# Will this change to a Trainium2 kernel pass its check?

The kernel runs 3 model parts in a row (persimmon, moonl, qwen317) on the 8 cores of one Trainium2 chip. It is written with Tile and Bass and kept as a source tree under src/, which a build step joins into one file. The check builds it, runs it in the instruction-level simulator with the race detector on, and compares the outputs with a reference. The source before the change passes.

## The change

~~~diff
--- a/src/persimmon/norm_in.py
+++ b/src/persimmon/norm_in.py
@@ -41,11 +41,12 @@
         for _ in range(n):
             last = job.pe.matmul(bank.f32, x[:, :128], x[:, :512], start=True, stop=True)
         self.warmed = job.P.tick(last)
-    def stats(self, t):
-        job, room, x = self.job, self.rooms.next(), getattr(self.job.mem, f"input{t}")
+    def stats(self, t, parts=range(4)):
+        job, x = self.job, getattr(self.job.mem, f"input{t}")
+        room = self.rooms.next() if parts.start == 0 else self.tile[t][1]
         job.touch(room.t, x)
         hold(job.dve, job.x_marks[t], room.free)
-        self.tile[t] = x, room, part_stats(job, [(i, x[:, 512 * i : 512 * i + 512]) for i in range(4)], room.t[:])
+        self.tile[t] = x, room, part_stats(job, [(i, x[:, 512 * i : 512 * i + 512]) for i in parts], room.t[:])
     def root(self, t):
         x, room, last = self.tile[t]
         self.job.touch(room.t)
--- a/src/persimmon/opening.py
+++ b/src/persimmon/opening.py
@@ -16,11 +16,12 @@
         plan.load_norm_columns(job, columns)
         tables.load_identity(job)
         plan.load_projections(job, 0)
-        tables.load(job)
+        plan.load_rows(job, self.rows)
         plan.load_tile(job, 1)
         plan.load_projections(job, 1)
+        tables.load(job)
         plan.load_tile(job, 2)
-        plan.load_rows(job, self.rows, self.angles)
+        plan.load_angles(job, self.angles)
         plan.load_own_rows(job, 0, batches[0])
         self.own = [[b.landed()] for b in batches]
         norms.constants(job)
@@ -36,21 +37,16 @@
         norm_in.columns(job, columns.landed())
         self.entry.norm(0)
         self.enter(0)
-        tables.cast_rest(job)
+        spread_rows(job, self.rows.landed(), self.angles.landed(), self.banks(2))
         measured = norm_in.measure_own(job, self.own[1])
-        self.entry.stats(1)
+        self.entry.stats(1, range(0, 2))
         normed = norm_in.norm_own(job, measured)
-        self.entry.root(1)
-        self.entry.norm(1)
-        self.entry.warm(m.banks[5], 7)
+        self.entry.stats(1, range(2, 4))
+        self.entry.warm(m.banks[1], 5)
         self.part(0, range(0, 8))
         job.touch(m.firstT1)
         marks, _ = norm_in.flip(job, m.normed1, norm_in.ROWS, m.firstT1, normed, m.banks[4:6])
         job.result([m.firstT1], marks)
-    def spread(self, vectors):
-        tables.vectors(self.job, vectors)
-        spread_rows(self.job, self.rows.landed(), self.angles.landed(), self.banks(2))
-        turn_tables(self.job)
     def arrange(self):
         marks = norm_in.arrange(self.job)
         plan.load_weights(self.job, marks[-2:])
@@ -73,20 +69,25 @@
         self.entry.flip(t, self.mem.banks[6:8])
     def projections(self, vectors):
         e = self.entry
+        turn_tables(self.job)
+        e.root(1)
+        tables.cast_rest(self.job)
+        self.part(0, range(8, 16))
+        e.norm(1)
+        self.enter(1)
+        tables.vectors(self.job, vectors)
         e.stats(2)
-        self.part(0, range(8, 16))
-        self.enter(1)
-        self.spread(vectors)
+        self.part(1, range(0, 8))
+        self.begin(0)
         e.root(2)
         e.norm(2)
-        self.begin(0)
-        self.part(1, range(0, 8))
+        self.part(1, range(8, 16))
         self.enter(2)
-        self.part(1, range(8, 16))
         self.measure(0)
         self.begin(1)
+        self.part(2, range(0, 8))
         self.finish(0)
-        self.part(2, range(0, 12))
+        self.part(2, range(8, 12))
         self.flip(0, 7)
         self.part(2, range(12, 16))
         self.arrange()
--- a/src/persimmon/plan.py
+++ b/src/persimmon/plan.py
@@ -90,15 +90,17 @@
     for j, n in enumerate("qkv"):
         w = job.ins[f"persimmon_w_{n}"].rearrange("(p k) c -> p k c", k=16)
         job.wqkv_marks[part].append(job.stream.load(m.wqkv[:, j, ks, :], w[:, ks, :]))
-def load_rows(job, batch, angles):
+def load_rows(job, batch):
     m, ins, at = job.mem, job.ins, 0
-    job.touch(m.small_rows, m.angles)
+    job.touch(m.small_rows)
     for n in ("b_q", "b_k", "b_v", "g_qn", "g_kn"):
         src = ins[f"persimmon_{n}"].rearrange("(o c) -> o c", o=1)
         batch.load(m.small_rows[:, at : at + src.shape[1]], src)
         at += src.shape[1]
+def load_angles(job, batch):
+    job.touch(job.mem.angles)
     for j, n in enumerate(("cos", "sin")):
-        angles.load(m.angles[:, j], ins[f"persimmon_{n}"].rearrange("(t p) c -> p t c", p=128))
+        batch.load(job.mem.angles[:, j], job.ins[f"persimmon_{n}"].rearrange("(t p) c -> p t c", p=128))
 def load_weights(job, after):
     m, ins, load = job.mem, job.ins, job.stream.load
     job.touch(m.wo, m.wup, m.wdn1)
--- a/src/persimmon/rotate.py
+++ b/src/persimmon/rotate.py
@@ -14,13 +14,12 @@
     hold(pe, job.ones_ready, landed, *(b.free for b in banks))
     pe.matmul(banks[0].f32, m.ones[:1, :], m.small_rows[:, :512], start=True, stop=True)
     full = job.P.tick(pe.matmul(banks[1].f32[:, :384], m.ones[:1, :], m.small_rows[:, 512:], start=True, stop=True))
-    hold(job.dve, full)
-    banks[0].free = job.V.tick(job.dve.tensor_copy(m.qkv_bias[:, :512], banks[0].f32))
     hold(job.act, full)
+    gains = m.head_gain[:].rearrange("p j e -> p (j e)")
+    job.act.activation(gains, banks[1].f32[:, 256:384], Act.Copy)
     job.act.activation(m.qkv_bias[:, 512:], banks[1].f32[:, :256], Act.Copy)
-    gains = m.head_gain[:].rearrange("p j e -> p (j e)")
-    banks[1].free = job.A.tick(job.act.activation(gains, banks[1].f32[:, 256:384], Act.Copy))
-    job.spread_marks = [banks[0].free, banks[1].free]
+    banks[0].free = banks[1].free = job.A.tick(job.act.activation(m.qkv_bias[:, :512], banks[0].f32, Act.Copy))
+    job.spread_marks = [banks[0].free]
     job.angles_landed = angles_landed
 def tables(job):
     m, pool, G = job.mem, job.pool, job.G
~~~

## Review

The diff reorders src/persimmon/opening.py: loads, the spread of small rows into banks(2), stats(1) in two halves, and warm moved from banks[5] to banks[1]. In which order do the calls stand, and which banks does each name?

~~~text
$ cat -n src/persimmon/opening.py | sed -n '1,80p'
1	from src.common import norms, tables
2	from src.common.stream import Batch
3	from src.persimmon import norm_in, plan
4	from src.persimmon.qkv import project
5	from src.persimmon.rotate import Rotation, clear, ones, spread_rows
6	from src.persimmon.rotate import tables as turn_tables
7	class Opening:
8	    def __init__(self, job):
9	        m = self.mem = job.mem
10	        self.job, job.x_marks, job.wqkv_marks = job, [], [[], []]
11	        batches = [Batch(job, engine, f"own_rows{half}") for half, engine in enumerate((job.sp, job.act))]
12	        columns, self.rows, self.angles = (Batch(job, job.sp, f"{n}_landed") for n in ("columns", "rows", "angles"))
13	        job.act.preload_act_table_set("natural_log_exp_and_others")
14	        plan.load_own_rows(job, 1, batches[1])
15	        plan.load_tile(job, 0)
16	        plan.load_norm_columns(job, columns)
17	        tables.load_identity(job)
18	        plan.load_projections(job, 0)
19	        tables.load(job)
20	        plan.load_tile(job, 1)
21	        plan.load_projections(job, 1)
22	        plan.load_tile(job, 2)
23	        plan.load_rows(job, self.rows, self.angles)
24	        plan.load_own_rows(job, 0, batches[0])
25	        self.own = [[b.landed()] for b in batches]
26	        norms.constants(job)
27	        ones(job)
28	        job.v_marks, job.qkT_marks = [None] * 6, [None] * 6
29	        clear(job)
30	        self.entry, self.rotation, self.sets, self.full = norm_in.Entry(job), Rotation(job), {}, {}
31	        self.flipped = self.entry.flipped
32	        self.entry.warm(m.banks[7], 8)
33	        self.entry.stats(0)
34	        self.entry.root(0)
35	        tables.cast(job)
36	        norm_in.columns(job, columns.landed())
37	        self.entry.norm(0)
38	        self.enter(0)
39	        tables.cast_rest(job)
40	        measured = norm_in.measure_own(job, self.own[1])
41	        self.entry.stats(1)
42	        normed = norm_in.norm_own(job, measured)
43	        self.entry.root(1)
44	        self.entry.norm(1)
45	        self.entry.warm(m.banks[5], 7)
46	        self.part(0, range(0, 8))
47	        job.touch(m.firstT1)
48	        marks, _ = norm_in.flip(job, m.normed1, norm_in.ROWS, m.firstT1, normed, m.banks[4:6])
49	        job.result([m.firstT1], marks)
50	    def spread(self, vectors):
51	        tables.vectors(self.job, vectors)
52	        spread_rows(self.job, self.rows.landed(), self.angles.landed(), self.banks(2))
53	        turn_tables(self.job)
54	    def arrange(self):
55	        marks = norm_in.arrange(self.job)
56	        plan.load_weights(self.job, marks[-2:])
57	        self.flipped.update(dict.fromkeys(range(3, 6), marks))
58	    def banks(self, t):
59	        return (self.mem.banks[t], self.mem.banks[3 + t]) if t < 3 else (self.mem.banks[1], self.mem.banks[3])
60	    def part(self, t, blocks):
61	        self.full[t] = project(self.job, t, self.flipped[t], *self.banks(t), blocks)
62	    def quarter(self, t, i):
63	        self.part(t, range(4 * i, 4 * i + 4))
64	    def begin(self, t):
65	        self.sets[t] = self.rotation.begin(t, self.full[t], *self.banks(t))
66	    def measure(self, t):
67	        self.rotation.measure(self.sets[t])
68	    def finish(self, t):
69	        self.rotation.finish(self.sets[t])
70	    def flip(self, t, bank):
71	        self.rotation.flip(t, self.sets[t], self.mem.banks[bank])
72	    def enter(self, t):
73	        self.entry.flip(t, self.mem.banks[6:8])
74	    def projections(self, vectors):
75	        e = self.entry
76	        e.stats(2)
77	        self.part(0, range(8, 16))
78	        self.enter(1)
79	        self.spread(vectors)
80	        e.root(2)
~~~

The file gives banks(2) as banks 2 and 5 (lines 58-59), the own-row flip on banks 4 and 5 (line 48), and warm on bank 5 before line 46. The diff also changes src/persimmon/norm_in.py. How do stats, root, norm, warm and flip wait, and what decides a room's release?

~~~text
$ cat -n src/persimmon/norm_in.py | sed -n '1,80p'
1	from concourse import mybir
2	from src.common.flip import flip_rows
3	from src.common.norms import layer_stats, part_stats
4	from src.common.order import Ring, Slot, hold
5	from src.persimmon.config import BLOCKS, EPS
6	Op, Act = mybir.AluOpType, mybir.ActivationFunctionType
7	ROWS = 48
8	ON_ACT = (2, 5, 8, 11, 14)
9	def columns(job, landed):
10	    m = job.mem
11	    job.touch(m.norm_cols16, m.norm_cols)
12	    hold(job.dve, landed)
13	    job.norm_cols_ready = job.V.tick(job.dve.tensor_copy(m.norm_cols[:], m.norm_cols16[:]))
14	def measure_own(job, arrived):
15	    m, x = job.mem, job.mem.rows1[:ROWS, :]
16	    job.touch(m.rows1, m.room)
17	    hold(job.dve, *arrived)
18	    last = part_stats(job, [(i, x[:, 512 * i : 512 * i + 512]) for i in range(4)], m.room[:ROWS, :])
19	    return layer_stats(job, last, EPS, m.room[:ROWS, :])
20	def norm_own(job, measured):
21	    m, (mean, scale, ready) = job.mem, measured
22	    job.touch(m.rows1, m.normed1, m.room)
23	    hold(job.dve, ready)
24	    return job.V.tick(job.dve.tensor_scalar(m.normed1[:], m.rows1[:ROWS, :], mean, scale, Op.subtract, Op.mult))
25	def flip(job, src, rows, out, normed, banks, each=None):
26	    m = job.mem
27	    job.touch(src, m.norm_cols)
28	    hold(job.dve, job.norm_cols_ready)
29	    hold(job.act, job.norm_cols_ready)
30	    block = lambda k: src[:].rearrange("p (c k) -> p k c", k=BLOCKS)[:, k, :]
31	    gain, bias = m.norm_cols[:, 0, :], m.norm_cols[:, 1, :]
32	    return flip_rows(job, block, rows, BLOCKS, banks, out, gain, bias, (normed, job.tables_ready), room=m.first_room, each=each)
33	class Entry:
34	    def __init__(self, job):
35	        m = job.mem
36	        self.job, self.rooms, self.tile, self.flipped = job, Ring([Slot(m.room2), Slot(m.room_b)]), {}, {}
37	    def warm(self, bank, n):
38	        job, x = self.job, self.job.mem.input0
39	        job.touch(x, bank.pair)
40	        hold(job.pe, job.x_marks[0])
41	        for _ in range(n):
42	            last = job.pe.matmul(bank.f32, x[:, :128], x[:, :512], start=True, stop=True)
43	        self.warmed = job.P.tick(last)
44	    def stats(self, t):
45	        job, room, x = self.job, self.rooms.next(), getattr(self.job.mem, f"input{t}")
46	        job.touch(room.t, x)
47	        hold(job.dve, job.x_marks[t], room.free)
48	        self.tile[t] = x, room, part_stats(job, [(i, x[:, 512 * i : 512 * i + 512]) for i in range(4)], room.t[:])
49	    def root(self, t):
50	        x, room, last = self.tile[t]
51	        self.job.touch(room.t)
52	        self.tile[t] = x, room, layer_stats(self.job, last, EPS, room.t[:])
53	    def norm(self, t):
54	        job, dve = self.job, self.job.dve
55	        x, room, (mean, scale, ready) = self.tile[t]
56	        job.touch(x, room.t)
57	        hold(dve, ready, self.warmed)
58	        room.free = job.V.tick(dve.tensor_scalar(x[:], x[:], mean, scale, Op.subtract, Op.mult))
59	    def flip(self, t, banks):
60	        job, (x, room, _) = self.job, self.tile[t]
61	        job.touch(job.mem.hT)
62	        out = job.mem.hT[:, :, 128 * t : 128 * t + 128]
63	        self.flipped[t] = []
64	        flip(job, x, 128, out, room.free, banks, self.flipped[t])
65	def arrange(job):
66	    m, marks = job.mem, []
67	    src = m.first1
68	    job.touch(m.hT)
69	    for k in range(BLOCKS):
70	        dst = m.hT[:, k, 384:].rearrange("p (t r i) -> p r t i", t=3, r=8)
71	        part = src[:, :, k, :].rearrange("p r (t i) -> p r t i", i=16)
72	        if k in ON_ACT:
73	            marks.append(job.A.tick(job.act.activation(dst, part, Act.Copy)))
74	        else:
75	            marks.append(job.V.tick(job.dve.tensor_copy(dst, part)))
76	    job.result([src], [marks[-1], marks[-2]])
77	    return marks
~~~

Lines 37-43 show that warm holds x_marks[0] and no bank.free, and lines 44-58 show that a room is released in norm. Those lines do not show how part_stats places partial sums when called twice. Where are part_stats, layer_stats, room2, room_b, spread_marks, angles_landed, cast_rest and the table functions defined and used?

~~~text
$ grep -rnE 'def (part_stats|layer_stats|flip_rows|hold|cast|cast_rest|vectors|load|load_identity|project|spread_rows|ones|constants)\b|spread_marks|angles_landed|ones_ready|rest_ready|tables_ready|room_b\b|room2\b|\.projections\(' src
src/qwen317/project.py:6:def project(job, bank):
src/common/flip.py:4:def flip_rows(job, block, rows, blocks, banks, out, gain, bias=None, wait=(), keep=slice(None), room=None, each=None):
src/common/warm.py:5:        hold(job.pe, job.tables_ready, bank.free)
src/common/stream.py:6:    def load(self, dst, src, after=()):
src/common/stream.py:17:    def load(self, dst, src):
src/common/tables.py:10:def load(job):
src/common/tables.py:20:def load_identity(job):
src/common/tables.py:24:def cast(job):
src/common/tables.py:28:    job.tables_ready = job.V.tick(job.dve.tensor_copy(m.table16[:, :P], m.table32[:, :P]))
src/common/tables.py:31:def cast_rest(job):
src/common/tables.py:33:    job.tables_ready = job.V.tick(job.dve.tensor_copy(job.mem.table16[:, P:], job.mem.table32[:, P:]))
src/common/tables.py:41:def vectors(job, names):
src/common/tables.py:54:    hold(job.pe, job.tables_ready, job.vec_landed, bank.free)
src/common/order.py:19:def hold(engine, *marks):
src/common/columns.py:32:    hold(pe, ready, job.ones_ready, bank.free)
src/common/norms.py:5:def constants(job):
src/common/norms.py:17:def part_stats(job, parts, room):
src/common/norms.py:21:def layer_stats(job, last, eps, room, first=0):
src/persimmon/norm_in.py:32:    return flip_rows(job, block, rows, BLOCKS, banks, out, gain, bias, (normed, job.tables_ready), room=m.first_room, each=each)
src/persimmon/norm_in.py:36:        self.job, self.rooms, self.tile, self.flipped = job, Ring([Slot(m.room2), Slot(m.room_b)]), {}, {}
src/persimmon/plan.py:46:    put("room_b", (128, 32), F32, 180416, (0, 0))
src/persimmon/plan.py:76:    put("room2", (128, 32), F32, 210656, (0, 11))
src/persimmon/program.py:17:        first.projections(vectors)
src/persimmon/rotate.py:8:def ones(job):
src/persimmon/rotate.py:10:    job.ones_ready = job.V.tick(job.dve.memset(job.mem.ones[:], 1.0))
src/persimmon/rotate.py:11:def spread_rows(job, landed, angles_landed, banks):
src/persimmon/rotate.py:14:    hold(pe, job.ones_ready, landed, *(b.free for b in banks))
src/persimmon/rotate.py:23:    job.spread_marks = [banks[0].free, banks[1].free]
src/persimmon/rotate.py:24:    job.angles_landed = angles_landed
src/persimmon/rotate.py:28:    hold(pool, *job.spread_marks, job.angles_landed)
src/persimmon/rotate.py:63:        hold(dve, full, s.squared, s.summed, *job.spread_marks)
src/persimmon/qkv.py:3:def project(job, t, flipped, qk_bank, v_bank, blocks=range(BLOCKS)):
src/build.py:158:def load(name):
~~~

The grep places both part_stats and layer_stats in src/common/norms.py at lines 17 and 21, and spread_marks in src/persimmon/rotate.py at lines 23, 28 and 63; room2 and room_b lie at different offsets in plan.py. Does part_stats write by absolute index i, so that two halves fill one room, and which engines does layer_stats use?

~~~text
$ cat -n src/common/norms.py | sed -n '1,45p'
1	from concourse import mybir
2	from src.common.order import hold
3	Act = mybir.ActivationFunctionType
4	EPS = {1e-5: 0, 1e-6: 1}
5	def constants(job):
6	    job.touch(job.mem.eps)
7	    for eps, at in EPS.items():
8	        job.eps_ready = job.V.tick(job.dve.memset(job.mem.eps[:, at : at + 1], eps))
9	def inverse_root(job, out, src, scale, eps, ready, first=0):
10	    act, A = job.act, job.A
11	    job.touch(job.mem.eps)
12	    hold(act, ready, job.eps_ready)
13	    bias = job.mem.eps[first : first + out.shape[0], EPS[eps] : EPS[eps] + 1]
14	    last = A.tick(act.activation(out, src, Act.Ln, bias=bias, scale=scale))
15	    hold(act, last)
16	    return A.tick(act.activation(out, out, Act.Exp, scale=-0.5))
17	def part_stats(job, parts, room):
18	    for i, part in parts:
19	        last = job.V.tick(job.dve.bn_stats(room[:, 6 * i : 6 * i + 6], part))
20	    return last
21	def layer_stats(job, last, eps, room, first=0):
22	    dve, V = job.dve, job.V
23	    hold(dve, last)
24	    last = V.tick(dve.bn_aggr(room[:, 24:26], room[:, :24]))
25	    return room[:, 24:25], room[:, 26:27], inverse_root(job, room[:, 26:27], room[:, 25:26], 1.0, eps, last, first)
~~~

The same grep places spread_rows in src/persimmon/rotate.py at line 11 and the readers of spread_marks at lines 28 and 63. The diff moves the bias copy from DVE to ACT and leaves one mark. Which engines read qkv_bias, head_gain and the two banks, and which marks do they hold?

~~~text
$ cat -n src/persimmon/rotate.py | sed -n '1,80p'
1	from concourse import mybir
2	from src.common.norms import inverse_root
3	from src.common.order import Ring, hold
4	from src.persimmon.config import EPS, HEAD, SCALE, TILES, TURN
5	Op, Act = mybir.AluOpType, mybir.ActivationFunctionType
6	AX = mybir.AxisListType
7	PARTS = ((slice(0, TURN), slice(TURN, 2 * TURN), -1.0), (slice(TURN, 2 * TURN), slice(0, TURN), 1.0))
8	def ones(job):
9	    job.touch(job.mem.ones)
10	    job.ones_ready = job.V.tick(job.dve.memset(job.mem.ones[:], 1.0))
11	def spread_rows(job, landed, angles_landed, banks):
12	    m, pe = job.mem, job.pe
13	    job.touch(m.ones, m.small_rows, m.qkv_bias, m.head_gain, *(b.pair for b in banks))
14	    hold(pe, job.ones_ready, landed, *(b.free for b in banks))
15	    pe.matmul(banks[0].f32, m.ones[:1, :], m.small_rows[:, :512], start=True, stop=True)
16	    full = job.P.tick(pe.matmul(banks[1].f32[:, :384], m.ones[:1, :], m.small_rows[:, 512:], start=True, stop=True))
17	    hold(job.dve, full)
18	    banks[0].free = job.V.tick(job.dve.tensor_copy(m.qkv_bias[:, :512], banks[0].f32))
19	    hold(job.act, full)
20	    job.act.activation(m.qkv_bias[:, 512:], banks[1].f32[:, :256], Act.Copy)
21	    gains = m.head_gain[:].rearrange("p j e -> p (j e)")
22	    banks[1].free = job.A.tick(job.act.activation(gains, banks[1].f32[:, 256:384], Act.Copy))
23	    job.spread_marks = [banks[0].free, banks[1].free]
24	    job.angles_landed = angles_landed
25	def tables(job):
26	    m, pool, G = job.mem, job.pool, job.G
27	    job.touch(m.turn_a, m.turn_b, m.angles, m.head_gain)
28	    hold(pool, *job.spread_marks, job.angles_landed)
29	    cos, sin = m.angles[:, 0], m.angles[:, 1]
30	    for j, scale in ((0, SCALE), (1, 1.0)):
31	        every = lambda cut: m.head_gain[:, j, cut].unsqueeze(1).broadcast_to([128, TILES, cut.stop - cut.start])
32	        rest = slice(2 * TURN, HEAD)
33	        for to, other, sign in PARTS:
34	            pool.tensor_tensor(m.turn_a[:, :, j, to], cos, every(to), Op.mult)
35	            last = G.tick(pool.tensor_tensor(m.turn_b[:, :, j, to], sin, every(other), Op.mult))
36	            hold(pool, last)
37	            last = G.tick(pool.tensor_scalar(m.turn_b[:, :, j, to], m.turn_b[:, :, j, to], sign * scale, None, Op.mult))
38	        last = G.tick(pool.tensor_copy(m.turn_a[:, :, j, rest], every(rest)))
39	        if scale != 1.0:
40	            hold(pool, last)
41	            last = G.tick(pool.tensor_scalar(m.turn_a[:, :, j, :], m.turn_a[:, :, j, :], scale, None, Op.mult))
42	    job.turn_ready = last
43	def clear(job):
44	    m = job.mem
45	    job.touch(m.qz)
46	    for half in range(2):
47	        other = slice(64 - 64 * half, 128 - 64 * half)
48	        job.q_cleared = job.G.tick(job.pool.memset(m.qz[other, half::2, :], 0.0))
49	        hold(job.pool, job.q_cleared)
50	class Scratch:
51	    def __init__(self, m, i):
52	        self.qk, self.turned, self.squares = (getattr(m, f"{n}{i}") for n in ("qk", "turned", "squares"))
53	        self.crossed, self.qkr, self.sums = (getattr(m, f"{n}{i}") for n in ("crossed", "qkr", "qk_sums"))
54	        self.squared = self.reduced = self.summed = self.flipped = self.ready = None
55	class Rotation:
56	    def __init__(self, job):
57	        self.job, self.sets = job, Ring([Scratch(job.mem, i) for i in range(2)])
58	    def begin(self, t, full, qk_bank, v_bank):
59	        job, m, s = self.job, self.job.mem, self.sets.next()
60	        dve, act, pool = job.dve, job.act, job.pool
61	        job.touch(m.qkv_bias, m.v, m.turn_a, m.turn_b, qk_bank.pair, v_bank.pair)
62	        job.touch(s.qk, s.turned, s.squares, s.crossed)
63	        hold(dve, full, s.squared, s.summed, *job.spread_marks)
64	        flat = s.qk[:].rearrange("p h e -> p (h e)")
65	        qk = qk_bank.free = job.V.tick(dve.tensor_tensor(flat, qk_bank.f32, m.qkv_bias[:, :512], Op.add))
66	        hold(act, qk, s.reduced)
67	        s.squared = job.A.tick(act.activation(s.squares[:], s.qk[:], Act.Square))
68	        v_bank.free = job.V.tick(dve.tensor_tensor(m.v[:, t, :], v_bank.f32[:, :256], m.qkv_bias[:, 512:], Op.add))
69	        job.v_marks[t] = v_bank.free
70	        four = lambda ap: ap.rearrange("p (j h) e -> p j h e", j=2)
71	        spread = lambda ap: ap.unsqueeze(2).broadcast_to([128, 2, 4, ap.shape[-1]])
72	        hold(pool, qk, job.turn_ready, s.ready)
73	        turned = job.G.tick(pool.tensor_tensor(four(s.turned[:]), four(s.qk[:]), spread(m.turn_a[:, t]), Op.mult))
74	        for to, other, _ in PARTS:
75	            crossed = four(s.crossed[:, :, to])
76	            last = job.G.tick(pool.tensor_tensor(crossed, four(s.qk[:, :, other]), spread(m.turn_b[:, t, :, to]), Op.mult))
77	        hold(pool, turned, last)
78	        both = s.turned[:, :, : 2 * TURN]
79	        s.summed = job.G.tick(pool.tensor_tensor(both, both, s.crossed[:], Op.add))
80	        return s
~~~

The same grep places load, cast, cast_rest and vectors in src/common/tables.py between lines 10 and 54. The diff delays load and cast_rest, and cast_rest sets tables_ready. Which DMA marks do cast and cast_rest hold, and what does vectors need from cast_rest and from its bank?

~~~text
$ cat -n src/common/tables.py | sed -n '1,75p'
1	import numpy as np
2	from src.common.arena import BF16, F32
3	from src.common.order import hold
4	from src.common.stream import Batch
5	P = 128
6	OUT_OF_SIGHT = -1e30
7	SEL = 80
8	SWAP = 2 * P + 2 * SEL + 16
9	OWN = SWAP + P
10	def load(job):
11	    table = np.zeros((P, OWN + 48), np.float32)
12	    table[:, P : 2 * P] = np.where(np.arange(P)[:, None] >= np.arange(P)[None, :], 0.0, OUT_OF_SIGHT)
13	    table[np.arange(P), 2 * P + SEL + np.arange(P) % 16] = 1.0
14	    table[np.arange(P), SWAP + (np.arange(P) ^ 32)] = 1.0
15	    table[:48, OWN:], table[48, OWN:] = np.eye(48), 1.0
16	    source = job.nc.inline_tensor(table[:, P:], name="tables")
17	    batch = Batch(job, job.sp, "tables_landed")
18	    batch.load(job.mem.table32[:, P:], source[:, :])
19	    job.table_landed = batch.landed()
20	def load_identity(job):
21	    batch = Batch(job, job.sp, "identity_landed")
22	    batch.load(job.mem.table32[:, :P], job.nc.inline_tensor(np.eye(P, dtype=np.float32), name="identity")[:, :])
23	    job.identity_landed = batch.landed()
24	def cast(job):
25	    m = job.mem
26	    job.touch(m.table32, m.table16)
27	    hold(job.dve, job.identity_landed)
28	    job.tables_ready = job.V.tick(job.dve.tensor_copy(m.table16[:, :P], m.table32[:, :P]))
29	    job.ident = m.table16[:, :P]
30	    job.causal = m.table16[:, P : 2 * P]
31	def cast_rest(job):
32	    hold(job.dve, job.table_landed)
33	    job.tables_ready = job.V.tick(job.dve.tensor_copy(job.mem.table16[:, P:], job.mem.table32[:, P:]))
34	def adder(job, tile, rows):
35	    start = 2 * P + SEL - 16 * tile
36	    return job.mem.table16[:, start : start + rows]
37	def own(job, rows):
38	    return job.mem.table16[:49, OWN : OWN + rows]
39	def swap(job):
40	    return job.mem.table16[:, SWAP : SWAP + P]
41	def vectors(job, names):
42	    m, at, first = job.mem, 0, {}
43	    job.touch(m.vec_rows)
44	    batch = Batch(job, job.sp, "vectors_landed")
45	    for name in names:
46	        src = job.ins[name]
47	        n = src.shape[0] // P
48	        batch.load(m.vec_rows[at : at + n, :], src.rearrange("(n p) -> n p", p=P))
49	        first[name], at = at, at + n
50	    job.vec_first, job.vec_count, job.vec_landed = first, at, batch.landed()
51	def columns(job, bank):
52	    m, n = job.mem, job.vec_count
53	    job.touch(m.vec_rows, m.vec_cols, bank.pair)
54	    hold(job.pe, job.tables_ready, job.vec_landed, bank.free)
55	    flipped = job.P.tick(job.pe.transpose(bank.b16[:, :n], m.vec_rows[:n, :], job.ident[:n, :n]))
56	    hold(job.dve, flipped)
57	    bank.free = job.cols_ready = job.V.tick(job.dve.tensor_copy(m.vec_cols[:, :n], bank.b16[:, :n]))
58	def column(job, name, k):
59	    at = job.vec_first[name] + k
60	    return job.mem.vec_cols[:, at : at + 1]
61	def all_columns(job, name, n):
62	    at = job.vec_first[name]
63	    return job.mem.vec_cols[:, at : at + n]
~~~

tables.py shows that cast_rest sets tables_ready on DVE after table_landed, and that columns, not vectors, uses a bank. Hazards so far: a reused byte range under table32, small_rows, qkv_bias or head_gain; warm on bank 1 without bank.free; spread against flip on bank 5; a tables_ready reader before cast_rest. The earlier grep named plan.py lines 46 and 76: which offsets and spans do these tiles have?

~~~text
$ cat -n src/persimmon/plan.py | sed -n '1,80p'
1	import concourse.bass as bass
2	from src.common import attend
3	from src.common.arena import BF16, F32
4	EIGHT = ("core_a", "core_b", "hbm")
5	SHARDS = {
6	    **{f"persimmon_w_{n}": (None, EIGHT) for n in ("q", "k", "v", "up")},
7	    **{f"persimmon_b_{n}": (EIGHT,) for n in ("q", "k", "v", "up")},
8	    **{f"persimmon_w_{n}": (EIGHT, None) for n in ("o", "down")},
9	}
10	VECTORS = [f"persimmon_{n}" for n in ("g_m", "b_m", "b_up", "b_down")]
11	def place(mem):
12	    put = mem.place
13	    for t in range(3):
14	        put(f"input{t}", (128, 2048), BF16, 4096 * t, (0, 0))
15	    put("first1", (128, 8, 16, 48), BF16, 12288, (0, 0))
16	    put("gathered0", (128, 8, 16, 32), BF16, 24576, (1, 4))
17	    put("gathered1", (128, 8, 16, 16), BF16, 32768, (1, 4))
18	    put("gathered2", (128, 8, 16, 48), BF16, 36864, (1, 4))
19	    put("hT", (128, 16, 768), BF16, 24576, (0, 0))
20	    for i in range(6):
21	        put(f"recv{i}", (128, 2048), BF16, 4096 * i, (1, 11))
22	    put("wqkv", (128, 3, 16, 256), BF16, 49152, (0, 0))
23	    put("wup", (128, 16, 1024), BF16, 73728, (0, 4))
24	    put("wdn0", (128, 2, 2048), BF16, 106496, (3, 6))
25	    put("wdn1", (128, 6, 2048), BF16, 114688, (0, 6))
26	    put("qz", (128, 4, 768), BF16, 106496, (0, 2))
27	    put("wo", (128, 2, 2048), BF16, 139264, (0, 2))
28	    put("kT", (128, 2, 768), BF16, 147456, (1, 2))
29	    put("v", (128, 6, 256), BF16, 153600, (0, 2))
30	    put("hidT", (128, 8, 6, 128), BF16, 139264, (3, 6))
31	    for i in range(2):
32	        put(f"qk{i}", (128, 8, 64), F32, 156672 + 2048 * i, (0, 0))
33	        put(f"turned{i}", (128, 8, 64), F32, 160768 + 2048 * i, (0, 0))
34	        put(f"squares{i}", (128, 8, 64), F32, 164864 + 2048 * i, (0, 0))
35	        put(f"crossed{i}", (128, 8, 32), F32, 168960 + 1024 * i, (0, 0))
36	        put(f"qkr{i}", (128, 512), BF16, 171008 + 1024 * i, (0, 0))
37	        put(f"qk_sums{i}", (128, 16), F32, 180288 + 64 * i, (0, 1))
38	    put("turn_a", (128, 6, 2, 64), F32, 206432, (0.5, 0.5))
39	    put("turn_b", (128, 6, 2, 32), F32, 193536, (0.5, 0.5))
40	    put("angles", (128, 2, 6, 16), BF16, 177792, (0, 0))
41	    put("head_gain", (128, 2, 64), F32, 183744, (0, 0))
42	    put("small_rows", (1, 896), BF16, 184256, (0, 0))
43	    put("norm_cols16", (128, 2, 16), BF16, 179968, (0, 0))
44	    put("norm_cols", (128, 2, 16), F32, 180032, (0, 0))
45	    put("qkv_bias", (128, 768), BF16, 190976, (0.5, 0.5))
46	    put("room_b", (128, 32), F32, 180416, (0, 0))
47	    put("first_room", (128, 11, 48), F32, 186304, (0, 0))
48	    put("normed1", (48, 2048), BF16, 173056, (0, 0))
49	    put("table32", (128, 608), F32, 181248, (0, 0))
50	    put("vec_rows", (128, 128), BF16, 186048, (0, 0))
51	    for g, (n, at) in enumerate(((32, 156672), (16, 158720), (48, 159744))):
52	        put(f"resP{g}", (128, 16, n), F32, at, (1, 7))
53	    for half, at in enumerate((162816, 171008)):
54	        put(f"yP{half}", (128, 16, 48), BF16, at, (5, 9))
55	    for name, dtype, at in (("sums", BF16, 162816), ("squares", BF16, 164352), ("centered", F32, 165888), ("scaled", F32, 168960)):
56	        put(f"{name}P", (128, 768), dtype, at, (1, 4))
57	    put("rootsP", (128, 48), F32, 172032, (1, 4))
58	    put("meansP", (128, 48), F32, 172224, (1, 4))
59	    for i in range(2):
60	        put(f"relu{i}", (128, 384), F32, 151552 + 1536 * i, (3, 4))
61	    attend.place(mem, "p_", 173056, (1, 2))
62	    for i in range(3):
63	        put(f"send{i}", (128, 2048), BF16, 181248 + 4096 * i, (1, 10))
64	    put("firstT1", (128, 16, 48), BF16, 195072, (0, 0))
65	    put("flipped0", (128, 16, 32), BF16, 193536, (1, 4))
66	    put("flipped1", (128, 16, 16), BF16, 194560, (1, 4))
67	    put("flipped2", (128, 16, 48), BF16, 195072, (1, 4))
68	    put("rows0", (49, 2048), BF16, 196608, (0, 9))
69	    put("rows1", (49, 2048), BF16, 200704, (0, 9))
70	    for t in range(6):
71	        put(f"page{t}", (128, 2048), BF16, 106496 + 4096 * t if t < 4 else 139264 + 4096 * (t - 4), (7, 7))
72	    put("table16", (128, 608), BF16, 204800, (0, 11))
73	    put("vec_cols", (128, 128), F32, 212032, (0, 11))
74	    put("ones", (128, 128), BF16, 211776, (0, 11))
75	    put("room", (128, 32), F32, 210528, (0, 11))
76	    put("room2", (128, 32), F32, 210656, (0, 11))
77	    put("eps", (128, 2), F32, 210784, (0, 11))
78	def load_tile(job, t):
79	    x = getattr(job.mem, f"input{t}")
80	    job.touch(x)
~~~

plan.py lines 11-77 give byte ranges: table32 ends at 183680 (181248 + 608*4), head_gain spans 183744 to 184256, small_rows ends at 186048 (184256 + 896*2), first_room starts at 186304, so these do not meet. Those lines show no waits. The grep pointed to src/common/flip.py line 4: which part of table16 and which bank.free does flip_rows hold?

~~~text
$ grep -rnE . src/common/flip.py
1:from concourse import mybir
2:from src.common.order import hold
3:Op, Act = mybir.AluOpType, mybir.ActivationFunctionType
4:def flip_rows(job, block, rows, blocks, banks, out, gain, bias=None, wait=(), keep=slice(None), room=None, each=None):
5:    pe, act, dve, marks = job.pe, job.act, job.dve, []
6:    first = blocks // 3 if each is None else blocks // 2
7:    runs = lambda ap: ap.rearrange("p k (j i) -> p k j i", i=16)
8:    one = lambda columns, k: columns[:, k : k + 1]
9:    job.touch(job.mem.table16)
10:    hold(pe, *wait)
11:    for which, bank in enumerate(banks):
12:        ks = range(first, blocks) if which else range(first)
13:        job.touch(bank.pair)
14:        hold(pe, bank.free)
15:        for at, k in enumerate(ks):
16:            last = pe.transpose(bank.b16[:, rows * at : rows * at + rows], block(k), job.ident[:rows, :rows])
17:        full = job.P.tick(last)
18:        hold(dve if which else act, full)
19:        src = runs(bank.b16[:, : rows * len(ks)].rearrange("p (k r) -> p k r", r=rows))[:, :, keep]
20:        dst = runs(out[:, ks.start : ks.stop, :])
21:        if which and each is None:
22:            spread = lambda columns: columns[:, first:].unsqueeze(2).unsqueeze(3).broadcast_to([128, *dst.shape[1:]])
23:            if bias is None:
24:                bank.free = job.V.tick(dve.tensor_tensor(dst, src, spread(gain), Op.mult))
25:            else:
26:                job.touch(room)
27:                scaled = runs(room[:, : len(ks), : dst.shape[2] * 16])
28:                bank.free = job.V.tick(dve.tensor_tensor(scaled, src, spread(gain), Op.mult))
29:                hold(dve, bank.free)
30:                marks.append(job.V.tick(dve.tensor_tensor(dst, scaled, spread(bias), Op.add)))
31:                continue
32:        else:
33:            for at, k in enumerate(ks):
34:                if which:
35:                    last = dve.tensor_scalar(dst[:, at], src[:, at], one(gain, k), one(bias, k), Op.mult, Op.add)
36:                else:
37:                    shift = 0.0 if bias is None else one(bias, k)
38:                    last = act.activation(dst[:, at], src[:, at], Act.Identity, bias=shift, scale=one(gain, k))
39:                if each is not None or at == len(ks) - 1:
40:                    bank.free = (job.V if which else job.A).tick(last)
(44 lines in all)
~~~

The diff swaps the order of DMA loads, and src/common/stream.py lines 6 and 17 were named as loads. plan.py line 92 uses job.stream.load for weights while tables and rows use Batch. Do these share a semaphore or a count that the new order shifts, and does a load wait on anything?

~~~text
$ grep -rnE . src/common/stream.py
1:from src.common.order import Mark, hold
2:class Stream:
3:    def __init__(self, job, depth):
4:        self.job, self.depth, self.count = job, depth, 0
5:        self.sems = [job.tc.alloc_semaphore(f"load{i}") for i in range(depth)]
6:    def load(self, dst, src, after=()):
7:        sp, lap, sem = self.job.sp, self.count // self.depth, self.sems[self.count % self.depth]
8:        if lap:
9:            sp.wait_ge(sem, 16 * lap)
10:        hold(sp, *after)
11:        sp.dma_start(dst, src).then_inc(sem, 16)
12:        self.count += 1
13:        return Mark(sem, 16 * lap + 16)
14:class Batch:
15:    def __init__(self, job, engine, name):
16:        self.engine, self.sem, self.count = engine, job.tc.alloc_semaphore(name), 0
17:    def load(self, dst, src):
18:        self.engine.dma_start(dst, src).then_inc(self.sem, 16)
19:        self.count += 1
20:    def landed(self):
21:        return Mark(self.sem, 16 * self.count)
~~~

src/common/order.py line 19 was named for hold. The spread now leaves a single ACT mark from its third copy while the two copies before it carry none. How does hold treat None and several marks, what does Ring.next return, and what does tick count?

~~~text
$ grep -rnE . src/common/order.py
1:from typing import NamedTuple
2:class Mark(NamedTuple):
3:    sem: object
4:    n: int
5:class Clock:
6:    def __init__(self, tc, name):
7:        self.sem, self.n = tc.alloc_semaphore(name), 0
8:    def tick(self, inst):
9:        inst.then_inc(self.sem, 1)
10:        self.n += 1
11:        return Mark(self.sem, self.n)
12:    def last(self):
13:        return Mark(self.sem, self.n)
14:class Known:
15:    counts = {}
16:    @classmethod
17:    def nothing(cls):
18:        cls.counts = {}
19:def hold(engine, *marks):
20:    latest = {}
21:    for m in marks:
22:        if m is not None and m.n > Known.counts.get((id(engine), id(m.sem)), 0):
23:            if id(m.sem) not in latest or m.n > latest[id(m.sem)].n:
24:                latest[id(m.sem)] = m
25:    for key, m in latest.items():
26:        Known.counts[id(engine), key] = m.n
27:        engine.wait_ge(m.sem, m.n)
28:class Ring:
29:    def __init__(self, items):
30:        self.items, self.k = list(items), 0
31:    def next(self):
32:        self.k += 1
33:        return self.items[(self.k - 1) % len(self.items)]
34:class Slot:
35:    def __init__(self, t):
36:        self.t, self.free = t, None
~~~

order.py shows that hold skips None and marks already known per engine, that Ring.next rotates, and that tick counts one per marked instruction; flip.py holds bank.free and, of table16, reads only ident up to line 40. qkv_bias and the turn tables have the span 0.5 in plan.py, and the spread now touches qkv_bias before firstT1. What do the spans do in src/common/arena.py?

~~~text
$ grep -rnE . src/common/arena.py
1:from concourse import mybir
2:from src.common.order import Ring
3:F32, BF16 = mybir.dt.float32, mybir.dt.bfloat16
4:SIZE = {F32: 4, BF16: 2}
5:BASE = 16512
6:BYTES = 212736
7:class Bank:
8:    def __init__(self, pair, half):
9:        self.pair = pair
10:        self.f32 = pair[:, 512 * half : 512 * half + 512]
11:        self.b16 = self.f32.bitcast(BF16)
12:        self.free = None
13:class Arena:
14:    def __init__(self, nc):
15:        self.nc, self.placed, self.mem = nc, [], {}
16:        self.slab = nc.alloc_sbuf_tensor("slab", [128, BYTES], mybir.dt.uint8)
17:        self.pairs = [nc.alloc_psum_tensor(f"pair{i}", [128, 1024], F32) for i in range(4)]
18:        self.banks = [Bank(self.pairs[i // 2], i % 2) for i in range(8)]
19:    def place(self, name, shape, dtype, at, phases):
20:        size = SIZE[dtype]
21:        for n in shape[1:]:
22:            size *= n
23:        assert at % 32 == 0 and at + size <= BYTES, (name, at, size)
24:        for other, lo, hi, first, last in self.placed:
25:            apart = at >= hi or lo >= at + size or phases[0] > last or first > phases[1]
26:            assert apart, f"{name} at {at}+{size} meets {other} at {lo}..{hi}"
27:        self.placed.append((name, at, at + size, *phases))
28:        self.mem[name] = self.nc.alloc_sbuf_tensor_at(name, list(shape), dtype, offset=BASE + at)
29:        return self.mem[name]
30:    def __getattr__(self, name):
31:        return self.__dict__["mem"][name]
32:    def numbered(self, name, numbers):
33:        return [self.mem[f"{name}{i}"] for i in numbers]
34:    def ring(self, *numbers):
35:        return Ring(self.banks[i] for i in numbers)
~~~

arena.py gives fixed placement with an overlap check at lines 24-26, in which spans 0 and 0.5 count as apart; no put of span 0 in plan.py lines 13-77 meets 190976 to 192512, 193536 to 195072 or 206432 to 209504. touch itself was not shown. Do other callers use spread or load_rows?

~~~text
$ grep -rnE '\.spread\(|load_rows|\.stats\(|qk_bank|v_bank|wqkv_marks|\.place\(|tables\.columns|first\.|Opening|[kb] == |blocks\.|hold\((job\.)?pe' src/persimmon
src/persimmon/norm_in.py:40:        hold(job.pe, job.x_marks[0])
src/persimmon/tail.py:33:        hold(pe, ready, bank.free)
src/persimmon/opening.py:7:class Opening:
src/persimmon/opening.py:10:        self.job, job.x_marks, job.wqkv_marks = job, [], [[], []]
src/persimmon/opening.py:23:        plan.load_rows(job, self.rows, self.angles)
src/persimmon/opening.py:33:        self.entry.stats(0)
src/persimmon/opening.py:41:        self.entry.stats(1)
src/persimmon/opening.py:76:        e.stats(2)
src/persimmon/opening.py:79:        self.spread(vectors)
src/persimmon/opening.py:96:        tables.columns(self.job, self.mem.banks[6])
src/persimmon/mlp.py:16:                hold(pe, job.wup_marks[k // 4])
src/persimmon/mlp.py:18:            last = pe.matmul(out, w, tokens[:, :, k, :], start=k == 0, stop=k == BLOCKS - 1)
src/persimmon/mlp.py:35:        hold(job.pe, bank.free)
src/persimmon/plan.py:61:    attend.place(mem, "p_", 173056, (1, 2))
src/persimmon/plan.py:92:        job.wqkv_marks[part].append(job.stream.load(m.wqkv[:, j, ks, :], w[:, ks, :]))
src/persimmon/plan.py:93:def load_rows(job, batch, angles):
src/persimmon/middle.py:15:    hold(job.pe, *job.own_marks[half])
src/persimmon/program.py:4:from src.persimmon.opening import Opening
src/persimmon/program.py:14:            first = Opening(job)
src/persimmon/program.py:17:        first.projections(vectors)
src/persimmon/program.py:22:                first.quarter(t, i)
src/persimmon/program.py:25:                    first.flip(t - 2, 7)
src/persimmon/program.py:26:                    first.measure(t - 1)
src/persimmon/program.py:28:                    first.finish(t - 1)
src/persimmon/program.py:29:            first.begin(t)
src/persimmon/program.py:32:        first.flip(4, 7)
src/persimmon/program.py:33:        first.measure(5)
src/persimmon/program.py:38:        first.finish(5)
src/persimmon/program.py:41:        first.flip(5, 7)
src/persimmon/program.py:42:        first.close()
src/persimmon/program.py:43:    return first.own, steps, waiting
src/persimmon/rotate.py:14:    hold(pe, job.ones_ready, landed, *(b.free for b in banks))
src/persimmon/rotate.py:58:    def begin(self, t, full, qk_bank, v_bank):
src/persimmon/rotate.py:61:        job.touch(m.qkv_bias, m.v, m.turn_a, m.turn_b, qk_bank.pair, v_bank.pair)
src/persimmon/rotate.py:65:        qk = qk_bank.free = job.V.tick(dve.tensor_tensor(flat, qk_bank.f32, m.qkv_bias[:, :512], Op.add))
src/persimmon/rotate.py:68:        v_bank.free = job.V.tick(dve.tensor_tensor(m.v[:, t, :], v_bank.f32[:, :256], m.qkv_bias[:, 512:], Op.add))
src/persimmon/rotate.py:69:        job.v_marks[t] = v_bank.free
src/persimmon/rotate.py:98:        hold(pe, s.ready, bank.free)
src/persimmon/qkv.py:3:def project(job, t, flipped, qk_bank, v_bank, blocks=range(BLOCKS)):
src/persimmon/qkv.py:5:    job.touch(m.hT, m.wqkv, qk_bank.pair, v_bank.pair)
(47 lines in all)
~~~

The last result shows program.py lines 14-17 calling Opening and then projections, no caller of spread, stats or load_rows outside opening.py among its printed lines, and qkv.py only to line 5; 7 of 47 lines were cut. The start flags and bank holds of project therefore stay open, as does touch. Does the changed kernel pass?

## Verdict

1. The change spreads the rows before own-row normalisation, splits stats(1), moves the second warm to bank 1, delays cast_rest and reorders loads and projections.
2. Stats: part_stats writes room[:, 6i:6i+6] (norms.py 17-20), so both halves fill room_b. The second half reuses tile[1][1]; layer_stats waits for its last V mark.
3. Banks: spread takes 2 and 5 (opening.py 58-59). Warm holds no bank.free (norm_in.py 37-43), so bank 5 would now meet the ACT copies; bank 1 avoids this. Printed opening lines show no earlier bank 1 use. The own-row flip holds bank 5's free (flip.py 14).
4. Spread marks: three ACT copies end in one tick. Pool and DVE hold it (rotate.py 28, 63). The first two copies rely on ACT finishing in order, likely sound.
5. Tables: flip_rows reads ident, cast earlier; cast_rest precedes enter(1) and holds table_landed.
6. Queues: each Batch has its own semaphore; a Stream lap waits for earlier loads on its semaphore, and a load also holds the marks in after (stream.py 6-13). The warm before norm(1) adds no wait on PE, since the first warm already held x_marks[0] (order.py 19-27); no cycle found.
7. Memory: no span-0 put in plan.py 13-77 meets qkv_bias, turn_a or turn_b.
8. Open: project's holds and start flags were not read. This weighs most, with bank 2 reused by part(2) after the ACT copies; project likely holds bank.free.

Forecast: passes.

## The check

~~~text
tile_stack_persimmon_moonl_qwen317.py: 44 modules, 2400 lines
Relative error of output 0 in the simulator: 3.547e-03
Relative error of output 1 in the simulator: 4.986e-03
Relative error of output 2 in the simulator: 5.137e-03
1 passed
~~~

## What the pass rests on

The check passed with relative errors of at most 5.137e-03, so the open item did no visible harm, but it did not show whether project holds the banks. The earlier grep named src/persimmon/qkv.py line 3. Does project hold bank.free and start per block range, so that the warm bank is the unguarded choice?

~~~text
$ cat -n src/persimmon/qkv.py | sed -n '1,25p'
1	from src.common.order import hold
2	from src.persimmon.config import BLOCKS, COLS
3	def project(job, t, flipped, qk_bank, v_bank, blocks=range(BLOCKS)):
4	    m, pe = job.mem, job.pe
5	    job.touch(m.hT, m.wqkv, qk_bank.pair, v_bank.pair)
6	    if blocks.start == 0:
7	        hold(pe, qk_bank.free, v_bank.free)
8	    for k in blocks:
9	        hold(pe, flipped[k])
10	        if k % 8 == 0:
11	            hold(pe, *job.wqkv_marks[k // 8])
12	        rows, first, last = m.hT[:, k, 128 * t : 128 * t + 128], k == 0, k == BLOCKS - 1
13	        pe.matmul(qk_bank.f32, rows, m.wqkv[:, 0:2, k, :], start=first, stop=last)
14	        end = pe.matmul(v_bank.f32[:, :COLS], rows, m.wqkv[:, 2, k, :], start=first, stop=last)
15	    return job.P.tick(end)
~~~

qkv.py lines 6-7 answer that project holds both bank.free marks at block 0, and line 12 sets start only there, which closes the open item. warm in norm_in.py lines 37-43 holds no bank.free, so the bank choice guards it. Does the kernel fail if warm returns to bank 5, right behind the spread?

The bank choice keeps the second warm away from the spread. spread_rows fills bank 5 with the v bias and gains, and ACT copies them out after the matmul mark. warm holds x_marks[0] and not bank.free, so on bank 5 its five PE matmuls have no order against the ACT reads of bank 5. The race detector should report a PE write against an ACT read on the PSUM pair that holds banks 4 and 5.

~~~diff
--- a/src/persimmon/opening.py
+++ b/src/persimmon/opening.py
@@ -42,7 +42,7 @@
         self.entry.stats(1, range(0, 2))
         normed = norm_in.norm_own(job, measured)
         self.entry.stats(1, range(2, 4))
-        self.entry.warm(m.banks[1], 5)
+        self.entry.warm(m.banks[5], 5)
         self.part(0, range(0, 8))
         job.touch(m.firstT1)
         marks, _ = norm_in.flip(job, m.normed1, norm_in.ROWS, m.firstT1, normed, m.banks[4:6])
~~~

PSUM bank conflict: the race detector should stop the run with PsumBankConflict on pair2, between a warm matmul writing bank 5 on PE and an ACT activation of spread_rows reading bank 5.

~~~text
tile_stack_persimmon_moonl_qwen317.py: 44 modules, 2400 lines
E   concourse.bass_interp.WorkerRaceCondition: Worker process crashed during simulation: 1 (exit code 1), 2 (exit code 1), 3 (exit code 1), 4 (exit code 1), 5 (exit code 1), 6 (exit code 1), 7 (exit code 1), 8 (exit code 1)
E   Worker 1 raised bass_rust.PsumBankConflict: PSUM bank conflict (core 0): Activation READ(pair2) and the earlier PE WRITE(pair2) both use PSUM bank 5, partitions 0-31, and nothing orders them: the earlier instruction is PE instruction #31 and engine Activation is only synchronized with PE instructions through #26. Two engines may not access one 2048-byte PSUM bank within the same 32-partition quadrant at the same time, reads included and whether or not their bytes overlap (here partitions 0-127 on PE and 0-127 on Activation): the bank is one single-ported RAM per partition and the hardware does not arbitrate. On trn2 the NEFF runs to completion and NRT reports TRAINIUM_NC_ERROR_TYPE_PSUM_COLLISION (NRT_EXEC_COMPLETED_WITH_ERR, code 1004), a colliding read can return corrupted data and a colliding Activation or DVE write is mostly dropped; measured for every pairing of a PE write, an Activation read or write and a DVE read or write in one block, clean across quadrants and across banks. Order the two with a semaphore wait, or put them on different banks. (neuron-cc's scheduler fence
E   Prior Instruction I-426 :  PE Matmult out=[dt.float32@pair2_set+512:[[1024, 128], [1, 512]]] in=[dt.bfloat16@timed_kernel/input0_96_set:[[2048, 128], [1, 512]], dt.bfloat16@timed_kernel/input0_96_set:[[2048, 128], [1, 128]]] start_tensor_calc=True stop_tensor_calc=True tile_size=(128, 128) tile_position=(0, 0)  update:S[pe_count]++1 layer=timed_kernel
E   Current Instruction I-401 : ACT Activation wait:S[pe_count]>=4 out=[dt.float32@timed_kernel/head_gain_134_set:[[128, 128], [1, 128]]] in=[dt.float32@pair2_set+768:[[1024, 128], [1, 128]], 0, 1, 0] func=ActivationFunctionType.Copy  layer=timed_kernel
E   Prior WRITE AP: PhysicalAccessPattern(ap=[[1024, 128], [1, 512]], offset=512, dtype=dt.float32, dynamic_ap_info=None, memref='pair2', memsetref='pair2_set', shape_register=None, bass_ap=None)
E   Current READ AP: PhysicalAccessPattern(ap=[[1024, 128], [1, 128]], offset=768, dtype=dt.float32, dynamic_ap_info=None, memref='pair2', memsetref='pair2_set', shape_register=None, bass_ap=None)
E   Prior Instruction Traceback:
E     File "test_sim_stack_persimmon_moonl_qwen317.py", line 1161, in test_tile_stack_persimmon_moonl_qwen317
E       _rtest()
E     File "test_sim_stack_persimmon_moonl_qwen317.py", line 867, in test_tile_stack_persimmon_moonl_qwen317
E       _ret = tile_stack_persimmon_moonl_qwen317_kernel(tc, ins, outs)
E     File "src/main.py:9, in tile_stack_persimmon_moonl_qwen317_kernel
E       schedule__run(common_job__Job(tc, ins, outs))
E     File "src/schedule.py:23, in schedule__run
E       opened = persimmon_program__opening(job, schedule__VECTORS)
E     File "src/persimmon/program.py:14, in persimmon_program__opening
E       first = persimmon_opening__Opening(job)
E     File "src/persimmon/opening.py:45, in __init__
E       self.entry.warm(m.banks[5], 5)
E     File "src/persimmon/norm_in.py:42, in warm
E       last = job.pe.matmul(bank.f32, x[:, :128], x[:, :512], start=True, stop=True)
E   Current Instruction Traceback:
E     File "test_sim_stack_persimmon_moonl_qwen317.py", line 1161, in test_tile_stack_persimmon_moonl_qwen317
E       _rtest()
E     File "test_sim_stack_persimmon_moonl_qwen317.py", line 867, in test_tile_stack_persimmon_moonl_qwen317
E       _ret = tile_stack_persimmon_moonl_qwen317_kernel(tc, ins, outs)
E     File "src/main.py:9, in tile_stack_persimmon_moonl_qwen317_kernel
E       schedule__run(common_job__Job(tc, ins, outs))
E     File "src/schedule.py:23, in schedule__run
E       opened = persimmon_program__opening(job, schedule__VECTORS)
E     File "src/persimmon/program.py:14, in persimmon_program__opening
E       first = persimmon_opening__Opening(job)
E     File "src/persimmon/opening.py:40, in __init__
E       persimmon_rotate__spread_rows(job, self.rows.landed(), self.angles.landed(), self.banks(2))
E     File "src/persimmon/rotate.py:19, in persimmon_rotate__spread_rows
E       job.act.activation(gains, banks[1].f32[:, 256:384], persimmon_rotate__Act.Copy)
E   (The other workers' errors are in this exception's `raised`, and on stderr.)
1 failed
~~~

## Why

In src/persimmon/norm_in.py, warm holds x_marks[0] and not bank.free. In the changed src/persimmon/opening.py, spread_rows stands before the second warm; its matmuls write banks 2 and 5, and ACT copies both out. With that warm on bank 1 the changed kernel passed. With only its bank set back to 5, the run failed: worker 1 raised PsumBankConflict between a warm matmul on PE and the gains copy on ACT, both in bank 5 of pair2, with nothing ordering them. The runs do not isolate the split stats, the single spread mark or the load order.

A warm without a hold on bank.free failed on bank 5 behind the spread; it held on bank 1 there, and on bank 5 ahead of the spread in the source before the change.

Read before the verdict: src/persimmon/opening.py:1-80, src/persimmon/norm_in.py:1-80, src/common/norms.py:1-45, src/persimmon/rotate.py:1-80, src/common/tables.py:1-75, src/persimmon/plan.py:1-80.
